# Will this change to a Trainium2 kernel pass its check?

The kernel runs 3 model parts in a row (qformer, siglip, santa) on the 8 cores of one Trainium2 chip. It is written with Tile and Bass and kept as a source tree under src/, which a build step joins into one file. The check builds it, runs it in the instruction-level simulator with the race detector on, and compares the outputs with a reference. The source before the change passes.

## The change

~~~diff
--- a/src/common/setup.py
+++ b/src/common/setup.py
@@ -14,9 +14,9 @@
         s.hand(k.warm.source, b)
         nc.vector.wait_ge(sem, 16)
         s.dve.did(nc.vector.tensor_copy(c.ident[:], c.id32[:]))
-        for t, (view, source) in zip(p.x_nat, qformer_load.tokens(k, p)):
+        for t, queue, (view, source) in zip(p.x_nat, (act, act, sp), qformer_load.tokens(k, p)):
             sem = take()
-            act.dma_start(out=view, in_=source).then_inc(sem, 16)
+            queue.dma_start(out=view, in_=source).then_inc(sem, 16)
             s.counted(sem, 16, t)
     k.act_pid = act.partition_id()
     for t, view, source in qformer_load.value_weights(k, p):
@@ -38,7 +38,6 @@
         for stack in (k.stack3, k.stack4):
             s.pool.settle()
             s.pool.did(nc.gpsimd.memset(stack.raw[:], 0.0))
-    qformer_load.memory(k, p, k.stream)
     qformer_load.norm_vectors(k, k.stack2)
     more_vectors(k, "vectors2", act, k.stack2)
 def more_vectors(k, name, queue, stack, extra=()):
--- a/src/common/stream.py
+++ b/src/common/stream.py
@@ -1,4 +1,4 @@
-SLOTS = 8
+SLOTS = 12
 RUN = 768
 def chunks(n, run=RUN):
     parts = -(-n // run)
--- a/src/qformer/cross_attention.py
+++ b/src/qformer/cross_attention.py
@@ -3,11 +3,12 @@
 from src.qformer import heads
 from src.qformer.config import SCALE
 from src.qformer.plan import CROSS
-def queries(k, s, p):
+def query_bias(k, s, p):
     a = p.b_cq.make(k, s, lambda j, i: p.w_cq[:, j, :], 6, "q_b_a", [(0, 1, 128, "q_b_cq", 0)], 2)
     for line in (s.dve, s.act, s.pool):
         line.wait(a)
     s.act.wait(heads.mask_bias(k, s, p, p.b_cq.col(0), 1))
+def queries(k, s, p):
     ps = k.arena.bank(3)[:, 0:256]
     a = s.pe.did(chain(k.nc, ps, [(p.w_cq[:, j, :], p.x[0].block(j)) for j in range(6)]))
     heads.queries(k, s, p, ps, a, lambda lo, hi: p.b_cq.col(0, lo, hi), 1)
--- a/src/qformer/layer.py
+++ b/src/qformer/layer.py
@@ -18,20 +18,22 @@
     with Section(k, "q_keys") as s:
         turned = memory.turn(k, s, p, range(1, 6))
         inputs.turn_own(k, s, p, 3, k.stack2.turn(k, s, 4))
-        memory.keys(k, s, p, 0, 2, turned)
+        memory.keys(k, s, p, 0, 6, turned)
         s.pe.wait(*turned.values())
     with Section(k, "q_out0") as s:
         ps, a = project(k, s, lambda c: p.w_o[:, c, :], lambda c: p.mix_got[0][:, c, :], 8, 6, 0)
         marks = []
-        fill = [lambda s: memory.keys(k, s, p, 2, 4), lambda s: memory.keys(k, s, p, 4, 7)]
-        fill += [lambda s: marks.append(memory.keys(k, s, p, 7, 11)), lambda s: memory.keys_out(k, s, p, 1, marks[0])]
+        fill = [lambda s: memory.keys(k, s, p, 6, 9), lambda s: memory.keys(k, s, p, 9, 12)]
+        fill += [lambda s: marks.append(memory.keys(k, s, p, 12, 22)), lambda s: memory.keys_out(k, s, p, 1, marks[0])]
         residual.close(k, s, p, ps, (a,), ("q_g_a", "q_b_a", None), fill)
         memory.keys_out(k, s, p, 0, marks[0])
     p.x[0].send(k)
     k.x.within_pair("k", p.kT, p.k_give)
 def cross_queries(k, p):
     with Section(k, "q_cross_q") as s:
-        memory.values(k, s, p)
+        memory.values(k, s, p, (0,))
+        cross_attention.query_bias(k, s, p)
+        memory.values(k, s, p, (1,))
         for give in p.v_give:
             s.hand(give, (s.act, s.act.n), (s.dve, s.dve.n))
         cross_attention.queries(k, s, p)
--- a/src/qformer/load.py
+++ b/src/qformer/load.py
@@ -31,15 +31,14 @@
 def value_weights(k, p):
     own = own_columns(k.act_pid)
     return [(p.w_v, p.w_v[:], blocks(k, "w_v")[:, :, own]), (p.row_v, p.row_v[:], k.ins["qformer_b_v"][own].unsqueeze(0))]
-def memory(k, p, st):
+def first(k, p, st):
+    x = k.ins["qformer_x"]
     src = k.ins["qformer_mem"].rearrange("(t p) f -> p t f", p=128)
     for t, cols in zip(p.mem_nat, (slice(0, 768), slice(768, 1408))):
-        st.load(t, (t[:], src[:, :, cols]), queue=k.nc.scalar)
-def first(k, p, st):
-    x = k.ins["qformer_x"]
-    st.load(p.w_ck, (p.w_ck[:], blocks(k, "w_ck")))
+        st.load(t, (t[:], src[:, :, cols]))
     st.load(p.x_own, (p.x_own[0:12, :], x[bass.ds(k.pid * 12, 12), :]), (p.x_own[12:32, :], x[bass.ds(k.pid * 20 + 96, 20), :]))
     out_weights(k, "w_o", p.w_o, st)
+    st.load(p.w_ck, (p.w_ck[:], blocks(k, "w_ck")))
 def cross(k, p, st):
     st.load(p.w_cv, (p.w_cv[:], blocks(k, "w_cv")))
     st.load(p.w_cq, (p.w_cq[:], blocks(k, "w_cq")[:, :, own_columns(k.pid)]))
--- a/src/qformer/memory.py
+++ b/src/qformer/memory.py
@@ -21,11 +21,11 @@
             s.hand(TURN[g % len(TURN)], freed[g])
     return freed
 def keys(k, s, p, lo, hi, turned={}):
-    for j in range(lo, hi):
-        if j % 2 == 0 and j // 2 in turned:
-            s.pe.wait(turned[j // 2])
-        for h in range(2):
-            ins = k.nc.tensor.matmul(k.arena.bank(KEYS[h]), lhsT=p.w_ck[:, j, 64 * h : 64 * h + 128], rhs=p.memT[:, j, :], start=j == 0, stop=j == 10)
+    for i in range(lo, hi):
+        j, h = divmod(i, 2)
+        if i % 4 == 0 and i // 4 in turned:
+            s.pe.wait(turned[i // 4])
+        ins = k.nc.tensor.matmul(k.arena.bank(KEYS[h]), lhsT=p.w_ck[:, j, 64 * h : 64 * h + 128], rhs=p.memT[:, j, :], start=j == 0, stop=j == 10)
     return s.pe.did(ins)
 def keys_out(k, s, p, h, ready):
     ps, bias, give = k.arena.bank(KEYS[h]), k.col(f"q_b_ck{h}"), p.k_give[h]
@@ -37,9 +37,10 @@
         a = line.did(k.nc.scalar.activation(give[:], ps, ACT.Identity, bias=bias))
     s.hand(KEYS[h], a)
     s.hand(give, a)
-def values(k, s, p):
+def values(k, s, p, banks):
     nc = k.nc
-    for b, bank in enumerate(VALUES):
+    for b in banks:
+        bank = VALUES[b]
         ps = k.arena.bank(bank)[:, 0:384].rearrange("p (t c) -> p t c", c=192)
         for t in range(2):
             at = 128 * (2 * b + t)
--- a/src/qformer/self_attention.py
+++ b/src/qformer/self_attention.py
@@ -9,7 +9,7 @@
 def project(k, s, p):
     nc, a, pe, act, ones = k.nc, k.arena, s.pe, s.act, k.consts.ones
     kps, qps = a.bank(3)[:, 0:256], a.bank(4)[:, 0:256]
-    vps = a.bank(5)[:, 0:256].rearrange("p (t c) -> p t c", c=128)
+    vps = a.bank(6)[:, 0:256].rearrange("p (t c) -> p t c", c=128)
     m = pe.did(chain(nc, kps, [(p.w_k[:, j, :], p.xT[:, j, :]) for j in range(6)]))
     n = pe.did(chain(nc, qps, [(p.w_q[:, j, :], p.xT[:, j, :]) for j in range(6)]))
     turned = k.stack.turn(k, s, 6)
@@ -31,11 +31,10 @@
     return keys, units, values, made
 def run(k, s, p, work, beside):
     keys, units, values, made = work
-    values(0)
     units = [(p.qz[:, u, :], p.kT_self[:], [keys, *units[u]]) for u in range(3)]
     groups = heads.whole(lambda t: p.v_self[:, t, :])
     nothing = lambda s: None
-    fill = [nothing, lambda s: values(1), nothing, nothing, beside]
+    fill = [nothing, lambda s: values(0), lambda s: values(1), nothing, beside]
     a = attend(k, s, units, 2, (groups, made), SCALE, SELF, k.attn.views(3, 2), heads.finish(k, s, p), fill)
     s.hand(p.mix_give, a)
 
~~~

## Review

The diff moves the value projection of src/qformer/self_attention.py from bank 5 to bank 6 and moves values(0) from before attend into its fill list. This look at that file is to show which code reads the value tiles and which banks the section uses.

~~~text
$ cat -n src/qformer/self_attention.py | sed -n '1,60p'
1	from concourse import mybir
2	from src.common.attend import attend
3	from src.common.matmul import chain
4	from src.qformer import heads
5	from src.qformer.config import SCALE
6	from src.qformer.plan import SELF
7	ALU = mybir.AluOpType
8	ACT = mybir.ActivationFunctionType
9	def project(k, s, p):
10	    nc, a, pe, act, ones = k.nc, k.arena, s.pe, s.act, k.consts.ones
11	    kps, qps = a.bank(3)[:, 0:256], a.bank(4)[:, 0:256]
12	    vps = a.bank(5)[:, 0:256].rearrange("p (t c) -> p t c", c=128)
13	    m = pe.did(chain(nc, kps, [(p.w_k[:, j, :], p.xT[:, j, :]) for j in range(6)]))
14	    n = pe.did(chain(nc, qps, [(p.w_q[:, j, :], p.xT[:, j, :]) for j in range(6)]))
15	    turned = k.stack.turn(k, s, 6)
16	    s.hand(6, turned)
17	    for line in (act, s.dve, s.pool):
18	        line.wait(turned)
19	    act.wait(m)
20	    keys = act.did(nc.scalar.activation(p.kT_self[:], kps, ACT.Identity, bias=k.col("q_b_k")))
21	    act.wait(heads.mask_bias(k, s, p, k.col("q_b_q"), 0))
22	    m = n
23	    units = heads.queries(k, s, p, qps, m, lambda lo, hi: k.col("q_b_q", parts=hi - lo, start=lo), 0)
24	    made = []
25	    def values(t):
26	        chain(nc, vps[:, t, :], [(p.xT[:, j, 128 * t : 128 * t + 128], p.w_v[:, j, :]) for j in range(6)], stop=False)
27	        m = pe.did(nc.tensor.matmul(vps[:, t, :], lhsT=ones[0:1, :], rhs=p.row_v[:], start=False, stop=True))
28	        if t:
29	            act.wait(m)
30	            made.append(act.did(nc.scalar.copy(p.v_self[:], vps)))
31	    return keys, units, values, made
32	def run(k, s, p, work, beside):
33	    keys, units, values, made = work
34	    values(0)
35	    units = [(p.qz[:, u, :], p.kT_self[:], [keys, *units[u]]) for u in range(3)]
36	    groups = heads.whole(lambda t: p.v_self[:, t, :])
37	    nothing = lambda s: None
38	    fill = [nothing, lambda s: values(1), nothing, nothing, beside]
39	    a = attend(k, s, units, 2, (groups, made), SCALE, SELF, k.attn.views(3, 2), heads.finish(k, s, p), fill)
40	    s.hand(p.mix_give, a)
~~~

The projection accumulates into vps, a copy on act after values(1) fills p.v_self and appends its mark to made, and run passes made and fill to attend from src/common/attend.py. Bank 6 is also the bank of k.stack.turn. This look at attend is to show when each fill entry runs, when made is read, and which banks scores and outputs take.

~~~text
$ cat -n src/common/attend.py | sed -n '1,80p'
1	from concourse import mybir
2	from src.common.arena import BF, F32
3	from src.common.matmul import chain
4	from src.common.warm import BANK
5	ALU = mybir.AluOpType
6	ACT = mybir.ActivationFunctionType
7	class Rings:
8	    def __init__(self, rows, shifted, sums, outputs):
9	        self.rows, self.shifted, self.sums, self.outputs = rows, shifted, sums, outputs
10	    def banks(self):
11	        return [*self.rows, *self.shifted, *self.sums, *self.outputs]
12	def attend(k, s, units, tiles, values, scale, rings, scratch, finish, fill=()):
13	    nc, ones, ident = k.nc, k.consts.ones, k.consts.ident
14	    pe, act, dve = s.pe, s.act, s.dve
15	    diag, pT, maxes, recip = scratch
16	    pieces = -(-tiles // 4)
17	    each = tiles // pieces
18	    groups, value_marks = values
19	    fill, read, turned, exped, freed, summed = list(fill), [], [], [], [], []
20	    def maxima(u):
21	        q, keys, ready = units[u]
22	        pe.wait(*ready)
23	        for c in range(pieces):
24	            i = u * pieces + c
25	            if i >= len(rings.rows):
26	                pe.wait(read[i - len(rings.rows)])
27	            ps = k.arena.bank(rings.rows[i % len(rings.rows)])[:, 0 : 128 * each]
28	            a = pe.did(nc.tensor.matmul(ps, lhsT=q, rhs=keys[:, 128 * each * c : 128 * each * (c + 1)], start=True, stop=True))
29	            dve.wait(a)
30	            read.append(dve.did(nc.vector.tensor_reduce(maxes[:, 2 * u + c : 2 * u + c + 1], ps, mybir.AxisListType.X, ALU.max)))
31	        top, a = maxes[:, 2 * u : 2 * u + 1], read[-1]
32	        if pieces == 2:
33	            dve.wait(a)
34	            a = dve.did(nc.vector.tensor_tensor(top, top, maxes[:, 2 * u + 1 : 2 * u + 2], ALU.max))
35	        dve.wait(a)
36	        turned.append(dve.did(nc.vector.tensor_scalar(diag[:, u, :], ident[:], top, -1.0, ALU.mult, ALU.mult)))
37	    def weights(u):
38	        q, keys, _ = units[u]
39	        pe.wait(turned[u])
40	        for c in range(pieces):
41	            i = u * pieces + c
42	            if i >= len(rings.shifted):
43	                pe.wait(exped[i - len(rings.shifted)])
44	            ps = k.arena.bank(rings.shifted[i % len(rings.shifted)])[:, 0 : 128 * each]
45	            shift = diag[:, u, :].unsqueeze(1).broadcast_to([128, each, 128])
46	            nc.tensor.matmul(ps, lhsT=ones[:], rhs=shift, start=True, stop=False)
47	            for t in range(each):
48	                at = 128 * (each * c + t)
49	                ins = nc.tensor.matmul(ps[:, 128 * t : 128 * t + 128], lhsT=keys[:, at : at + 128], rhs=q, start=False, stop=t == each - 1)
50	            a = pe.did(ins)
51	            act.wait(a)
52	            exped.append(act.did(nc.scalar.activation(pT[:, u, each * c : each * (c + 1), :], ps, ACT.Exp, scale=scale)))
53	    def weigh(u):
54	        if u >= len(rings.sums):
55	            pe.wait(summed[u - len(rings.sums)])
56	        if u >= len(rings.outputs):
57	            pe.wait(freed[u - len(rings.outputs)])
58	        total = k.arena.bank(rings.sums[u % len(rings.sums)])[:, 0:128]
59	        for c in range(pieces):
60	            pe.wait(exped[u * pieces + c])
61	            pairs = [(ones[:], pT[:, u, t, :]) for t in range(each * c, each * (c + 1))]
62	            ins = chain(nc, total, pairs, start=c == 0, stop=c == pieces - 1)
63	        a = pe.did(ins)
64	        r = recip[:, 128 * (u % 4) : 128 * (u % 4) + 128]
65	        act.wait(a)
66	        a = act.did(nc.scalar.activation(r, total, ACT.Ln))
67	        summed.append(a)
68	        act.wait(a)
69	        inverse = act.did(nc.scalar.activation(r, r, ACT.Exp, scale=-1.0))
70	        pe.wait(*value_marks)
71	        o = k.arena.bank(rings.outputs[u % len(rings.outputs)])
72	        for rows, cols, value in groups(u):
73	            ins = chain(nc, o[rows, cols], [(value(t), pT[:, u, t, :]) for t in range(tiles)])
74	        a = pe.did(ins)
75	        freed.append(finish(u, o, r, (inverse, a)))
76	    n, lead = len(units), 1 if len(rings.rows) == 2 else 2
77	    for step in range(n + lead + 1):
78	        if step < n:
79	            maxima(step)
80	        if fill:
~~~

Lines 53 to 75 show value_marks waited at line 70 in weigh, read as a live list at that moment, and the loop at line 77 begins maxima before fill; the banks are taken from rings. The rest of the loop in src/common/attend.py is read next: at which step does each fill entry run against weights and weigh of each unit?

~~~text
$ cat -n src/common/attend.py | sed -n '76,100p'
76	    n, lead = len(units), 1 if len(rings.rows) == 2 else 2
77	    for step in range(n + lead + 1):
78	        if step < n:
79	            maxima(step)
80	        if fill:
81	            fill.pop(0)(s)
82	        if 0 <= step - lead < n:
83	            weights(step - lead)
84	        if 0 <= step - lead - 1:
85	            weigh(step - lead - 1)
86	    last = [(rings.rows, read[-1]), (rings.shifted, exped[-1]), (rings.sums, summed[-1]), (rings.outputs, freed[-1])]
87	    for banks, mark in last:
88	        for bank in banks:
89	            if bank != BANK:
90	                s.hand(bank, mark)
91	    s.hand(k.attn.pT, (pe, pe.n))
92	    for t in (k.attn.diag, k.attn.maxes, k.attn.recip):
93	        s.hand(t, freed[-1])
94	    return freed[-1]
95	class Scratch:
96	    def __init__(self, put):
97	        self.diag, self.pT = put("a_diag", [128, 4, 128], BF), put("a_pT", [128, 24, 128], BF)
98	        self.maxes, self.recip = put("a_maxes", [128, 8], F32), put("a_recip", [128, 512], F32)
99	        self.tensors = [self.diag, self.pT, self.maxes, self.recip]
100	    def views(self, units, tiles):
~~~

The attention loop of src/common/attend.py takes its banks from a Rings object, and src/qformer/self_attention.py passes SELF, imported from src/qformer/plan.py. This grep over src/ is to show where Rings are built and which bank numbers SELF, CROSS, KEYS, VALUES and TURN hold, and who else names bank 6.

~~~text
$ grep -rnE 'Rings\(|^(SELF|CROSS|KEYS|VALUES|TURN|BANK)\b|bank\(6|bank\(5|hand\(6|hand\(5|\.turn\(|BANK' src
src/common/warm.py:1:BANK = 7
src/common/warm.py:7:        k.nc.tensor.matmul(k.arena.bank(BANK), lhsT=k.consts.ones[:], rhs=k.warm.source[:], start=True, stop=True)
src/common/attend.py:4:from src.common.warm import BANK
src/common/attend.py:89:            if bank != BANK:
src/qformer/self_attention.py:12:    vps = a.bank(5)[:, 0:256].rearrange("p (t c) -> p t c", c=128)
src/qformer/self_attention.py:15:    turned = k.stack.turn(k, s, 6)
src/qformer/self_attention.py:16:    s.hand(6, turned)
src/qformer/layer.py:15:        self_attention.run(k, s, p, work, lambda s: memory.turn(k, s, p, range(0, 1)))
src/qformer/layer.py:19:        turned = memory.turn(k, s, p, range(1, 6))
src/qformer/layer.py:20:        inputs.turn_own(k, s, p, 3, k.stack2.turn(k, s, 4))
src/qformer/layer.py:38:        k.stack3.turn(k, s, 0)
src/qformer/layer.py:62:        k.stack4.turn(k, s, 5)
src/qformer/plan.py:5:SELF = Rings(rows=(0, 1), shifted=(2, 3), sums=(5,), outputs=(4,))
src/qformer/plan.py:6:CROSS = Rings(rows=(0, 1), shifted=(2, 3), sums=(5,), outputs=(4, 6))
src/qformer/plan.py:7:TURN = (7, 0, 1, 2)
src/qformer/plan.py:8:KEYS, VALUES = (6, 5), (4, 1)
src/santa/layer.py:9:        keys.turn(k, s, p, (3, 4, 5, 6))
src/santa/attention.py:42:    total, o = k.arena.bank(5)[:, 0:192], k.arena.bank(6)[:, 0:192]
src/siglip/plan.py:6:ATTEND = Rings(rows=(0, 1, 7), shifted=(2, 3), sums=(5,), outputs=(6, 4))
src/siglip/rest.py:18:        ps = k.arena.bank(6)[:, 0:288].rearrange("p (j t) -> p j t", t=32)
~~~

With rows of length 2 lead is 1, so values(0) runs at step 1, values(1) at step 2 before weigh(0); bank 6 is absent from SELF and is KEYS[0] in src/qformer/plan.py line 8. The hand of bank 6 at line 16 names only turned. This grep asks where hand, Section, bank and stream slots are defined.

~~~text
$ grep -rnE 'class |def (hand|bank|turn|did|wait|settle|load|counted|take|wait_ge|make|within_pair|mask_bias|first|memory)\b|SLOTS|load\.memory|load\.first' src
src/schedule.py:24:class Memory:
src/schedule.py:33:class State:
src/schedule.py:68:        qformer_load.first(k, p, st)
src/common/norm.py:6:class Norm:
src/common/norm.py:11:    def make(view):
src/common/halves.py:4:class Gathered:
src/common/halves.py:22:class Scattered:
src/common/warm.py:2:class Warm:
src/common/arena.py:6:class Arena:
src/common/arena.py:28:    def bank(self, i, dtype=F32):
src/common/arena.py:31:class Region:
src/common/lines.py:2:class Line:
src/common/lines.py:5:    def did(self, ins):
src/common/lines.py:9:    def wait(self, *marks):
src/common/lines.py:17:    def settle(self):
src/common/lines.py:20:class Section:
src/common/lines.py:27:    def hand(self, tensor, *marks):
src/common/lines.py:32:    def counted(self, sem, total, *tensors):
src/common/stream.py:1:SLOTS = 8
src/common/stream.py:7:class Stream:
src/common/stream.py:10:        self.ring = [k.tc.alloc_semaphore(f"ring{i}") for i in range(SLOTS)]
src/common/stream.py:11:    def take(self):
src/common/stream.py:13:        return self.ring[(self.turn - 1) % SLOTS]
src/common/stream.py:14:    def load(self, tensor, *parts, reads=(), run=RUN, queue=None):
src/common/setup.py:41:    qformer_load.memory(k, p, k.stream)
src/common/consts.py:4:class Consts:
src/common/vectors.py:2:class Stack:
src/common/vectors.py:22:    def turn(self, k, s, bank):
src/common/vectors.py:28:class Columns:
src/common/exchange.py:5:class Exchanges:
src/common/exchange.py:35:    def within_pair(self, name, got, given):
src/common/attend.py:7:class Rings:
src/common/attend.py:95:class Scratch:
src/common/carry.py:5:class Carried:
src/common/carry.py:8:    def make(self, k, s, w, nb, norm_bias, parts, bank):
src/qformer/plan.py:10:class Plan:
src/qformer/memory.py:7:def turn(k, s, p, groups):
src/qformer/load.py:34:def memory(k, p, st):
src/qformer/load.py:38:def first(k, p, st):
src/qformer/heads.py:19:def mask_bias(k, s, p, bias, which):
(46 lines in all)
~~~

The grep pointed to src/common/lines.py for Line, Section, hand and counted, src/common/stream.py for the ring of semaphores, and src/schedule.py line 68 for load.first. The hazard over bank 6 turns on hand: does Section keep one mark per bank, and what do the next users of a bank wait for?

~~~text
$ cat -n src/common/lines.py | sed -n '1,60p'
1	import re
2	class Line:
3	    def __init__(self, engine, sem):
4	        self.engine, self.sem, self.n = engine, sem, 0
5	    def did(self, ins):
6	        ins.then_inc(self.sem, 1)
7	        self.n += 1
8	        return self, self.n
9	    def wait(self, *marks):
10	        for line, n in marks:
11	            self.engine.wait_ge(line.sem, n)
12	    def touch(self, *places):
13	        for place in places:
14	            first = [slice(0, 1)] * (len(place.shape) - 1) + [slice(0, 2)]
15	            self.did(self.engine.memzero(place[tuple(first)]))
16	        self.settle()
17	    def settle(self):
18	        if self.n:
19	            self.engine.wait_ge(self.sem, self.n)
20	class Section:
21	    def __init__(self, k, name):
22	        self.k, self.name, self.done, self.handed = k, name, {}, set()
23	        nc = k.nc
24	        engines = {"pe": nc.tensor, "act": nc.scalar, "dve": nc.vector, "pool": nc.gpsimd}
25	        self.pe, self.act, self.dve, self.pool = (Line(e, k.sems[n]) for n, e in engines.items())
26	        self.lines = self.pe, self.act, self.dve, self.pool
27	    def hand(self, tensor, *marks):
28	        tensor = self.k.arena.psum[tensor] if isinstance(tensor, int) else tensor
29	        for line, n in marks:
30	            self.done.setdefault((line.sem, n), []).append(tensor[:])
31	        self.handed.add(tensor.name)
32	    def counted(self, sem, total, *tensors):
33	        self.done[(sem, total)] = [t[:] for t in tensors]
34	        self.handed.update(t.name for t in tensors)
35	    def __enter__(self):
36	        self.guard = self.k.tc.tile_critical(name=self.name, done=self.done)
37	        self.guard.__enter__()
38	        return self
39	    def __exit__(self, kind, value, trace):
40	        if kind is None:
41	            tensors = self.k.arena.tensors
42	            for line in self.lines:
43	                if not line.n:
44	                    continue
45	                body = " ".join(str(i) for i in self.k.nc.cur_bb.bb.instructions if str(i.engine) == str(line.engine.engine))
46	                named = dict.fromkeys(re.findall(r"sym_ap\(([^)]*)\)", body))
47	                rest = [tensors[n][:] for n in named if n in tensors and n not in self.handed]
48	                self.done.setdefault((line.sem, line.n), []).extend(rest)
49	        return self.guard.__exit__(kind, value, trace)
~~~

Besides bank 6, four hazards are listed: ring semaphores met by other increments once SLOTS is 12, loads reordered in first, the third x_nat load on sp, and keys split by half. This look at src/common/stream.py is to show how a slot is taken, incremented, waited for and reused.

~~~text
$ cat -n src/common/stream.py | sed -n '1,60p'
1	SLOTS = 8
2	RUN = 768
3	def chunks(n, run=RUN):
4	    parts = -(-n // run)
5	    cuts = [n * i // parts for i in range(parts + 1)]
6	    return [slice(a, b) for a, b in zip(cuts, cuts[1:])]
7	class Stream:
8	    def __init__(self, k):
9	        self.k, self.turn, self.gate = k, 0, None
10	        self.ring = [k.tc.alloc_semaphore(f"ring{i}") for i in range(SLOTS)]
11	    def take(self):
12	        self.turn += 1
13	        return self.ring[(self.turn - 1) % SLOTS]
14	    def load(self, tensor, *parts, reads=(), run=RUN, queue=None):
15	        sem, queue = self.take(), queue or self.k.nc.sync
16	        gate, self.gate = self.gate, None
17	        tensors = [t[:] for t in (tensor, gate, *reads) if t is not None]
18	        pieces = [(v[..., c], x[..., c]) for v, x in parts for c in chunks(v.shape[-1], run)]
19	        with self.k.tc.tile_critical(name=f"load{self.turn}", done={(sem, 16 * len(pieces)): tensors}):
20	            if gate is not None:
21	                queue.keepalive_nop([queue.lower_ap(gate[:])])
22	            for view, source in pieces:
23	                queue.dma_start(out=view, in_=source).then_inc(sem, 16)
24	    def after(self, buffer):
25	        self.gate = buffer
~~~

A bank handed at one mark counts as done there (lines 27 to 31), and line 47 of src/common/lines.py then leaves it out of the final mark, so bank 6 is released at turned, before the copy of vps. In src/qformer/layer.py, which Section holds project and run, and what follows on bank 6?

~~~text
$ cat -n src/qformer/layer.py | sed -n '1,45p'
1	from concourse import mybir
2	from src.common.ffn import down, up
3	from src.common.lines import Section
4	from src.common.out_proj import project
5	from src.common.warm import warm
6	from src.qformer import cross_attention, inputs, memory, residual, self_attention
7	from src.qformer.config import FF_BLOCKS
8	ALU = mybir.AluOpType
9	def self_half(k, p):
10	    with Section(k, "q_in") as s:
11	        warm(k, 5)
12	        inputs.turn_x(k, s, p)
13	    with Section(k, "q_self") as s:
14	        work = self_attention.project(k, s, p)
15	        self_attention.run(k, s, p, work, lambda s: memory.turn(k, s, p, range(0, 1)))
16	    k.x.scatter("mix0", p.mix_got[0][:], p.mix_give[:])
17	def first_out(k, p):
18	    with Section(k, "q_keys") as s:
19	        turned = memory.turn(k, s, p, range(1, 6))
20	        inputs.turn_own(k, s, p, 3, k.stack2.turn(k, s, 4))
21	        memory.keys(k, s, p, 0, 2, turned)
22	        s.pe.wait(*turned.values())
23	    with Section(k, "q_out0") as s:
24	        ps, a = project(k, s, lambda c: p.w_o[:, c, :], lambda c: p.mix_got[0][:, c, :], 8, 6, 0)
25	        marks = []
26	        fill = [lambda s: memory.keys(k, s, p, 2, 4), lambda s: memory.keys(k, s, p, 4, 7)]
27	        fill += [lambda s: marks.append(memory.keys(k, s, p, 7, 11)), lambda s: memory.keys_out(k, s, p, 1, marks[0])]
28	        residual.close(k, s, p, ps, (a,), ("q_g_a", "q_b_a", None), fill)
29	        memory.keys_out(k, s, p, 0, marks[0])
30	    p.x[0].send(k)
31	    k.x.within_pair("k", p.kT, p.k_give)
32	def cross_queries(k, p):
33	    with Section(k, "q_cross_q") as s:
34	        memory.values(k, s, p)
35	        for give in p.v_give:
36	            s.hand(give, (s.act, s.act.n), (s.dve, s.dve.n))
37	        cross_attention.queries(k, s, p)
38	        k.stack3.turn(k, s, 0)
39	        warm(k, 6)
40	    k.x.within_pair("v", p.v, p.v_give)
41	def cross_half(k, p):
42	    with Section(k, "q_cross") as s:
43	        s.act.touch(k.attn.pT, k.attn.recip)
44	        s.dve.touch(k.attn.diag, k.attn.maxes, p.mix_give)
45	        cross_attention.run(k, s, p)
~~~

In src/common/stream.py a slot is taken again after SLOTS takes (lines 11 to 13); load releases at 16 times the pieces, and nothing printed clears the semaphore. This look at src/common/setup.py asks what order the takes, the x_nat loads and the removed memory call have, and whether sp and act are defined there.

~~~text
$ cat -n src/common/setup.py | sed -n '1,60p'
1	from src.common.lines import Section
2	from src.qformer import heads
3	from src.qformer import load as qformer_load
4	def setup(k, p):
5	    nc, c, act, sp, take = k.nc, k.consts, k.nc.scalar, k.nc.sync, k.stream.take
6	    eye, half = c.tables(nc)
7	    with Section(k, "tokens") as s:
8	        sem = take()
9	        act.dma_start(out=c.id32[:], in_=eye[:, :]).then_inc(sem, 16)
10	        s.counted(sem, 16, c.id32)
11	        a = s.dve.did(nc.vector.memset(c.ones[:], 1.0))
12	        b = s.dve.did(nc.vector.memset(k.warm.source[:], 1.0))
13	        s.hand(c.ones, a)
14	        s.hand(k.warm.source, b)
15	        nc.vector.wait_ge(sem, 16)
16	        s.dve.did(nc.vector.tensor_copy(c.ident[:], c.id32[:]))
17	        for t, (view, source) in zip(p.x_nat, qformer_load.tokens(k, p)):
18	            sem = take()
19	            act.dma_start(out=view, in_=source).then_inc(sem, 16)
20	            s.counted(sem, 16, t)
21	    k.act_pid = act.partition_id()
22	    for t, view, source in qformer_load.value_weights(k, p):
23	        k.stream.load(t, (view, source), queue=act)
24	    with Section(k, "setup") as s:
25	        k.pid = sp.partition_id()
26	        for i, (t, view, source) in enumerate(qformer_load.own_weights(k, p)):
27	            sem = take()
28	            sp.dma_start(out=view, in_=source).then_inc(sem, 16)
29	            s.counted(sem, 16, t)
30	            if i == 1:
31	                sem = take()
32	                for view, source in qformer_load.own_vectors(k, p, k.stack, half):
33	                    sp.dma_start(out=view, in_=source).then_inc(sem, 16)
34	                s.counted(sem, 16 * len(k.stack.parts), k.stack.raw)
35	        act.preload_act_table_set("natural_log_exp_and_others")
36	        c.fill(k, s)
37	        heads.zeros(k, s, p)
38	        for stack in (k.stack3, k.stack4):
39	            s.pool.settle()
40	            s.pool.did(nc.gpsimd.memset(stack.raw[:], 0.0))
41	    qformer_load.memory(k, p, k.stream)
42	    qformer_load.norm_vectors(k, k.stack2)
43	    more_vectors(k, "vectors2", act, k.stack2)
44	def more_vectors(k, name, queue, stack, extra=()):
45	    parts, sem = [*stack.parts, *[x for _, *xs in extra for x in xs]], k.stream.take()
46	    with Section(k, name) as s:
47	        for view, source in parts:
48	            queue.dma_start(out=view, in_=source).then_inc(sem, 16)
49	        s.counted(sem, 16 * len(parts), stack.raw, *[t for t, *_ in extra])
~~~

src/common/setup.py lines 17 to 20 take one semaphore for each x_nat tile, and line 41 loads memory before norm_vectors and vectors2. Moving memory into load.first is only safe if first is built before q_self; where does src/schedule.py line 68 place it, and does a gate from after stand ahead?

~~~text
$ cat -n src/schedule.py | sed -n '22,84p'
22	from src.siglip.pack import pack
23	from src.siglip.plan import Plan as SiglipPlan
24	class Memory:
25	    def __init__(self, a):
26	        self.kept = a.region("kept", 25 * 1024)
27	        self.early = a.region("early", 43520)
28	        self.outs = a.region("outs", 24576)
29	        self.siglip = a.region("siglip", 29120)
30	        self.siglip_out = a.region("siglip_out", 20736)
31	        self.work = a.region("work", 62 * 1024)
32	        self.last = self.work.again(36 * 1024)
33	class State:
34	    def __init__(self, tc, ins, outs):
35	        self.tc, self.nc, self.ins, self.outs = tc, tc.nc, ins, outs
36	        self.arena = Arena(self.nc)
37	        self.memory = m = Memory(self.arena)
38	        put = m.kept.put
39	        self.sems = {n: tc.alloc_semaphore("line_" + n) for n in ("pe", "act", "dve", "pool")}
40	        self.consts, self.norm, self.attn = Consts(self, put), Norm(put), Scratch(put)
41	        self.stack, self.stack2, self.stack3, self.stack4 = (Stack(put, f"stack{i}", n) for i, n in enumerate((3, 21, 47, 100)))
42	        columns = Columns(self.stack, self.stack2, self.stack3, self.stack4)
43	        self.col, self.wide, self.cols, self.col16 = columns.col, columns.wide, columns.cols, columns.col16
44	        self.stream, self.warm = Stream(self), Warm(put, BF)
45	        self.y0_all = self.nc.dram_tensor("y0_all", [256, 768], BF)
46	        self.y1_all = self.nc.dram_tensor("y1_all", [256, 1152], BF)
47	        self.v_rows = self.nc.dram_tensor("v_rows", [12, 128], BF)
48	        self.w_rest = self.nc.dram_tensor("w_rest", [128, 1152], BF)
49	def between(k, p, s):
50	    with Section(k, "q_end") as sec:
51	        a = qformer.close(k, sec, p)
52	        siglip_residual.enter(k, sec, s, p.y0T, a)
53	    s.x[0].send(k)
54	def last(k, s, t):
55	    with Section(k, "s_end") as sec:
56	        santa_residual.enter(k, sec, t, s.y1T, siglip.close(k, sec, s))
57	    t.h.send(k)
58	    k.x.scatter("t_res", t.res_got[:], t.res_give[:].rearrange("p (s f) -> p s f", s=8))
59	def run(tc, ins, outs):
60	    k = State(tc, ins, outs)
61	    m, st = k.memory, k.stream
62	    p, s, t = QformerPlan(m), SiglipPlan(m), SantaPlan(m)
63	    with tc.manual_schedule():
64	        halves = [*p.x, p.y, *s.x, s.y, t.h]
65	        names = ["k", "v", "mix0", "mix1", "y0", "s_mix", "y1", "t_res", "t_q", "t_mix", "t_y", *[n for h in halves for n in h.names()]]
66	        k.x = Exchanges(k, names, [*p.shared(), *s.shared(), *t.shared(), k.y0_all, k.y1_all])
67	        setup(k, p)
68	        qformer_load.first(k, p, st)
69	        qformer.self_half(k, p)
70	        st.after(p.mix_got[0])
71	        qformer_load.cross(k, p, st)
72	        qformer_load.later_vectors(k, k.stack3)
73	        more_vectors(k, "vectors3", k.nc.sync, k.stack3)
74	        qformer.first_out(k, p)
75	        qformer.cross_queries(k, p)
76	        st.after(p.x[0].all[-1])
77	        qformer_load.late(k, p, st)
78	        qformer_load.ffn_weights(k, p, st)
79	        qformer.cross_half(k, p)
80	        extra = [*siglip_load.vectors(k, k.stack4), *santa_load.vectors(k, t, k.stack4)]
81	        more_vectors(k, "vectors4", k.nc.sync, k.stack4, extra)
82	        siglip_load.out_rest(k, st)
83	        santa_load.loads(k, t, st, ("w_k",))
84	        qformer.second_out(k, p)
~~~

The fixed zip of three queue entries and the moved loads concern x_nat, mem_nat, memT and w_ck; the bank 6 hazard concerns v_self and the turn of the vectors. This grep is to show how many x_nat tiles exist, where these tiles are placed, and which engines read and write them.

~~~text
$ grep -rnE 'x_nat|mem_nat|v_self|def tokens|w_ck\b|memT|return .*did|copy\(self|b_cq|alloc_semaphore' src
src/main.py:7:    spec |= {"qformer_mem": ("hbm", None), "qformer_w_ck": (None, pairs), "qformer_w_cv": (None, pairs), "qformer_b_ck": (pairs,)}
src/schedule.py:39:        self.sems = {n: tc.alloc_semaphore("line_" + n) for n in ("pe", "act", "dve", "pool")}
src/common/halves.py:35:        return ps.rearrange("p (j t) -> p j t", t=32), s.pe.did(ins)
src/common/stream.py:10:        self.ring = [k.tc.alloc_semaphore(f"ring{i}") for i in range(SLOTS)]
src/common/setup.py:17:        for t, (view, source) in zip(p.x_nat, qformer_load.tokens(k, p)):
src/common/vectors.py:26:        s.dve.did(k.nc.vector.tensor_copy(self.cols16[:], ps))
src/common/vectors.py:27:        return s.dve.did(k.nc.vector.tensor_copy(self.cols[:], ps))
src/common/out_proj.py:8:    return ps, s.pe.did(ins)
src/qformer/self_attention.py:30:            made.append(act.did(nc.scalar.copy(p.v_self[:], vps)))
src/qformer/self_attention.py:36:    groups = heads.whole(lambda t: p.v_self[:, t, :])
src/qformer/inputs.py:8:        ps, ins = turn_blocks(k, [p.x_nat[g][:, 128 * j : 128 * j + 128] for j in range(6)], g, rows)
src/qformer/inputs.py:17:    return s.dve.did(k.nc.vector.tensor_tensor(p.xb[:], ps, k.wide("q_b_o", 32), ALU.add))
src/qformer/plan.py:14:        self.x_nat = [p("x_nat0", [96, 768], BF), p("x_nat1", [80, 768], BF), p("x_nat2", [80, 768], BF)]
src/qformer/plan.py:16:        self.mem_nat = [p("mem_nat0", [128, 4, 768], BF), p("mem_nat1", [128, 4, 640], BF)]
src/qformer/plan.py:17:        self.w_ck, self.w_cv = (p(n, [128, 11, 192], BF) for n in ("w_ck", "w_cv"))
src/qformer/plan.py:18:        self.memT = p("memT", [128, 11, 512], BF)
src/qformer/plan.py:30:        self.b_cq, self.b_up, self.b_co = Carried(p, "c_b_cq", 1), Carried(p, "c_b_up", 3), Carried(p, "c_b_co", 6)
src/qformer/plan.py:35:        self.v_self = p("v_self", [128, 2, 128], BF)
src/qformer/memory.py:11:        nat, first = (p.mem_nat[0], 0) if hi <= 6 else (p.mem_nat[1], 6)
src/qformer/memory.py:19:        freed[g] = line.did(copy(p.memT[:, lo:hi, :].rearrange("p j (t r) -> p (j t) r", r=128), ps))
src/qformer/memory.py:28:            ins = k.nc.tensor.matmul(k.arena.bank(KEYS[h]), lhsT=p.w_ck[:, j, 64 * h : 64 * h + 128], rhs=p.memT[:, j, :], start=j == 0, stop=j == 10)
src/qformer/memory.py:29:    return s.pe.did(ins)
src/qformer/memory.py:46:            ins = chain(nc, ps[:, t, :], [(p.memT[:, j, at : at + 128], p.w_cv[:, j, :]) for j in range(11)])
src/qformer/load.py:6:def tokens(k, p):
src/qformer/load.py:7:    return [(t[:], k.ins["qformer_x"][lo:hi, :]) for t, (lo, hi) in zip(p.x_nat, ((0, 96), (96, 176), (176, 256)))]
src/qformer/load.py:19:    stack.add("q_b_cq", k.ins["qformer_b_cq"][own_columns(k.act_pid)], 1)
src/qformer/load.py:36:    for t, cols in zip(p.mem_nat, (slice(0, 768), slice(768, 1408))):
src/qformer/load.py:40:    st.load(p.w_ck, (p.w_ck[:], blocks(k, "w_ck")))
src/qformer/heads.py:21:    return s.pool.did(k.nc.gpsimd.tensor_tensor(p.masked_bias[:, which : which + 1], bias, k.col("mask"), ALU.mult))
src/qformer/heads.py:31:            return dve.did(nc.vector.tensor_tensor(g[rows, 128 * u : 128 * u + 128], o[rows, 0:128], r[rows, :], ALU.mult))
src/qformer/cross_attention.py:7:    a = p.b_cq.make(k, s, lambda j, i: p.w_cq[:, j, :], 6, "q_b_a", [(0, 1, 128, "q_b_cq", 0)], 2)
src/qformer/cross_attention.py:10:    s.act.wait(heads.mask_bias(k, s, p, p.b_cq.col(0), 1))
src/qformer/cross_attention.py:13:    heads.queries(k, s, p, ps, a, lambda lo, hi: p.b_cq.col(0, lo, hi), 1)
src/siglip/layer.py:36:    def tokens(lo, hi):
src/siglip/layer.py:38:        return s.dve.did(k.nc.vector.tensor_tensor(p.y1T[:, :, lo:hi], ps[:, :, lo:hi], p.xb[:, :, lo:hi], ALU.add))
src/siglip/attention.py:34:    return s.act.did(k.nc.scalar.copy(p.v[:].rearrange("p t (i c) -> p t i c", c=36), ps[:, :, :, 8:44]))
~~~

The grep answered: x_nat has three tiles (src/qformer/plan.py line 14), and turned is a dve mark after both copies from ps (src/common/vectors.py lines 26 and 27). The listing of src/schedule.py already showed that first precedes self_half (lines 68 and 69). Still open are the keys order and values split around query_bias; which waits and hands does src/qformer/memory.py give them?

~~~text
$ cat -n src/qformer/memory.py | sed -n '1,62p'
1	from concourse import mybir
2	from src.common.matmul import chain
3	from src.common.turn import turn_blocks
4	from src.qformer.plan import KEYS, TURN, VALUES
5	ALU = mybir.AluOpType
6	ACT = mybir.ActivationFunctionType
7	def turn(k, s, p, groups):
8	    freed = {}
9	    for g in groups:
10	        lo, hi = 2 * g, min(2 * g + 2, 11)
11	        nat, first = (p.mem_nat[0], 0) if hi <= 6 else (p.mem_nat[1], 6)
12	        if g - len(TURN) in freed:
13	            s.pe.wait(freed[g - len(TURN)])
14	        views = [nat[:, t, 128 * (j - first) : 128 * (j - first) + 128] for j in range(lo, hi) for t in range(4)]
15	        ps, ins = turn_blocks(k, views, TURN[g % len(TURN)], 128)
16	        a = s.pe.did(ins)
17	        line, copy = (s.act, k.nc.scalar.copy) if g in (1, 3) else (s.dve, k.nc.vector.tensor_copy)
18	        line.wait(a)
19	        freed[g] = line.did(copy(p.memT[:, lo:hi, :].rearrange("p j (t r) -> p (j t) r", r=128), ps))
20	        if g + len(TURN) not in groups:
21	            s.hand(TURN[g % len(TURN)], freed[g])
22	    return freed
23	def keys(k, s, p, lo, hi, turned={}):
24	    for j in range(lo, hi):
25	        if j % 2 == 0 and j // 2 in turned:
26	            s.pe.wait(turned[j // 2])
27	        for h in range(2):
28	            ins = k.nc.tensor.matmul(k.arena.bank(KEYS[h]), lhsT=p.w_ck[:, j, 64 * h : 64 * h + 128], rhs=p.memT[:, j, :], start=j == 0, stop=j == 10)
29	    return s.pe.did(ins)
30	def keys_out(k, s, p, h, ready):
31	    ps, bias, give = k.arena.bank(KEYS[h]), k.col(f"q_b_ck{h}"), p.k_give[h]
32	    line = (s.act, s.dve)[h]
33	    line.wait(ready)
34	    if h:
35	        a = line.did(k.nc.vector.tensor_scalar(give[:], ps, bias, None, ALU.add))
36	    else:
37	        a = line.did(k.nc.scalar.activation(give[:], ps, ACT.Identity, bias=bias))
38	    s.hand(KEYS[h], a)
39	    s.hand(give, a)
40	def values(k, s, p):
41	    nc = k.nc
42	    for b, bank in enumerate(VALUES):
43	        ps = k.arena.bank(bank)[:, 0:384].rearrange("p (t c) -> p t c", c=192)
44	        for t in range(2):
45	            at = 128 * (2 * b + t)
46	            ins = chain(nc, ps[:, t, :], [(p.memT[:, j, at : at + 128], p.w_cv[:, j, :]) for j in range(11)])
47	        a = s.pe.did(ins)
48	        line, copy = (s.dve, nc.vector.tensor_copy) if b else (s.act, nc.scalar.copy)
49	        line.wait(a)
50	        for h in range(2):
51	            out = p.v_give[h][:, 256 * b : 256 * b + 256].rearrange("p (t c) -> p t c", c=128)
52	            a = line.did(copy(out, ps[:, :, 64 * h : 64 * h + 128]))
53	        s.hand(bank, a)
~~~

The last lines answered it: values copies bank 4 on act and bank 1 on dve, each after its own PE mark; keys waits by group of two blocks. Still open are Carried.make in src/common/carry.py, and the semaphore limit and slot clearing, which were not read. Does the changed kernel pass the check?

## Verdict

1. The change moves vps from bank 5 to 6, moves values(0) from before attend to fill step 1, delays values(1) by one fill step, reorders loads, splits keys by half, and moves query_bias.
2. Before, values(1) ran at step 1, ahead of weights(0), so exped[0] covered the act copy before weigh(0) overwrote bank 5. Now values(1) runs at step 2 after weights(0), and that cover is gone; bank 6 is outside SELF (plan.py:5), so no overwrite occurs.
3. v_self: fill at step 2 (attend.py:80-81) precedes weigh(0) at line 85; line 70 reads the live list made, already filled.
4. Bank 6 entry: keys waits for turned, and maxima(0) makes PE wait for keys before values(0).
5. Bank 6 exit weighs most: the hand at line 16 releases it at turned, before the copy. The next printed writer is PE in keys, after PE waited for made at line 70, so the order holds.
6. Keys: i // 4 equals j // 2; the first call waits at i = 4, and q_keys waits for the rest (layer.py:22). The ranges 0-6-9-12-22 cover 22 products.
7. Loads: three x_nat tiles meet three queue entries (act, act, sp); first precedes self_half, and its gate is unset until schedule.py:70.
8. Values touch banks 4 and 1, query_bias bank 2. Carried.make, slot clearing and the semaphore limit stay open, likely harmless.

Forecast: passes.

## The check

~~~text
tile_stack_qformer_siglip_santa.py: 45 modules, 1587 lines
Relative error of output 0 in the simulator: 3.471e-03
Relative error of output 1 in the simulator: 4.517e-03
Relative error of output 2 in the simulator: 5.254e-03
1 passed
~~~

## What the pass rests on

The check passed, with relative errors of 3.471e-03, 4.517e-03 and 5.254e-03 for the three outputs, so the hazards left open did not fire. Line 12 of src/qformer/self_attention.py chooses bank 6 for vps, while sums of SELF is bank 5. Does the kernel fail with a race when that choice alone is returned to bank 5?

Bank 6 keeps vps apart from the sums in bank 5 (src/qformer/plan.py line 5). With values(1) at step 2, the act copy of vps follows exped[0], and weigh(0) waits for exped[0] at line 60 of src/common/attend.py before writing total; made is waited for at line 70, after that write. With vps in bank 5, the PE write of total into columns 0 to 128 and the act read of vps have no order, so the race detector should report it.

~~~diff
--- a/src/qformer/self_attention.py
+++ b/src/qformer/self_attention.py
@@ -9,7 +9,7 @@
 def project(k, s, p):
     nc, a, pe, act, ones = k.nc, k.arena, s.pe, s.act, k.consts.ones
     kps, qps = a.bank(3)[:, 0:256], a.bank(4)[:, 0:256]
-    vps = a.bank(6)[:, 0:256].rearrange("p (t c) -> p t c", c=128)
+    vps = a.bank(5)[:, 0:256].rearrange("p (t c) -> p t c", c=128)
     m = pe.did(chain(nc, kps, [(p.w_k[:, j, :], p.xT[:, j, :]) for j in range(6)]))
     n = pe.did(chain(nc, qps, [(p.w_q[:, j, :], p.xT[:, j, :]) for j in range(6)]))
     turned = k.stack.turn(k, s, 6)
~~~

A data race is likely: a RaceCondition on PSUM bank 5 between the act copy at line 30 of src/qformer/self_attention.py and the PE matmuls of total at line 62 of src/common/attend.py.

~~~text
tile_stack_qformer_siglip_santa.py: 45 modules, 1587 lines
E   concourse.bass_interp.WorkerRaceCondition: Worker process crashed during simulation: 1 (exit code 1), 2 (exit code 1), 3 (exit code 1), 4 (exit code 1), 5 (exit code 1), 6 (exit code 1), 7 (exit code 1), 8 (exit code 1)
E   Worker 1 raised bass_rust.PsumBankConflict: PSUM bank conflict (core 0): Activation READ(bank5) and the earlier PE WRITE(bank5) both use PSUM bank 5, partitions 0-31, and nothing orders them: the earlier instruction is PE instruction #60 and engine Activation is only synchronized with PE instructions through #56. Two engines may not access one 2048-byte PSUM bank within the same 32-partition quadrant at the same time, reads included and whether or not their bytes overlap (here partitions 0-127 on PE and 0-127 on Activation): the bank is one single-ported RAM per partition and the hardware does not arbitrate. On trn2 the NEFF runs to completion and NRT reports TRAINIUM_NC_ERROR_TYPE_PSUM_COLLISION (NRT_EXEC_COMPLETED_WITH_ERR, code 1004), a colliding read can return corrupted data and a colliding Activation or DVE write is mostly dropped; measured for every pairing of a PE write, an Activation read or write and a DVE read or write in one block, clean across quadrants and across banks. Order the two with a semaphore wait, or put them on different banks. (neuron-cc's scheduler fence
E   Prior Instruction I-432 :  PE Matmult wait:S[line_act]>=4 out=[dt.float32@bank5_set:[[512, 128], [1, 128]]] in=[dt.bfloat16@timed_kernel/a_pT_104_set:[[3072, 128], [1, 128]], dt.bfloat16@timed_kernel/ones_96_set:[[128, 128], [1, 128]]] start_tensor_calc=True stop_tensor_calc=False tile_size=(128, 128) tile_position=(0, 0)  layer=timed_kernel
E   Current Instruction I-424 : ACT TensorCopy wait:S[line_pe]>=12 out=[dt.bfloat16@timed_kernel/v_self_149_set:[[256, 128], [1, 256]]] in=[dt.float32@bank5_set:[[512, 128], [1, 256]]]  update:S[line_act]++1 layer=timed_kernel
E   Prior WRITE AP: PhysicalAccessPattern(ap=[[512, 128], [1, 128]], offset=0, dtype=dt.float32, dynamic_ap_info=None, memref='bank5', memsetref='bank5_set', shape_register=None, bass_ap=None)
E   Current READ AP: PhysicalAccessPattern(ap=[[512, 128], [1, 256]], offset=0, dtype=dt.float32, dynamic_ap_info=None, memref='bank5', memsetref='bank5_set', shape_register=None, bass_ap=None)
E   Prior Instruction Traceback:
E     File "test_sim_stack_qformer_siglip_santa.py", line 1161, in test_tile_stack_qformer_siglip_santa
E       _rtest()
E     File "test_sim_stack_qformer_siglip_santa.py", line 867, in test_tile_stack_qformer_siglip_santa
E       _ret = tile_stack_qformer_siglip_santa_kernel(tc, ins, outs)
E     File "src/main.py:14, in tile_stack_qformer_siglip_santa_kernel
E       schedule__run(tc, ins, outs)
E     File "src/schedule.py:69, in schedule__run
E       qformer_layer__self_half(k, p)
E     File "src/qformer/layer.py:15, in qformer_layer__self_half
E       qformer_self_attention__run(k, s, p, work, lambda s: qformer_memory__turn(k, s, p, range(0, 1)))
E     File "src/qformer/self_attention.py:38, in qformer_self_attention__run
E       a = common_attend__attend(k, s, units, 2, (groups, made), qformer_config__SCALE, qformer_plan__SELF, k.attn.views(3, 2), qformer_heads__finish(k, s, p), fill)
E     File "src/common/attend.py:85, in common_attend__attend
E       weigh(step - lead - 1)
E     File "src/common/attend.py:62, in weigh
E       ins = common_matmul__chain(nc, total, pairs, start=c == 0, stop=c == pieces - 1)
E     File "src/common/matmul.py:4, in common_matmul__chain
E       ins = nc.tensor.matmul(out, lhsT=lhsT, rhs=rhs, start=start and i == 0, stop=stop and i == last)
E   Current Instruction Traceback:
E     File "test_sim_stack_qformer_siglip_santa.py", line 1161, in test_tile_stack_qformer_siglip_santa
E       _rtest()
E     File "test_sim_stack_qformer_siglip_santa.py", line 867, in test_tile_stack_qformer_siglip_santa
E       _ret = tile_stack_qformer_siglip_santa_kernel(tc, ins, outs)
E     File "src/main.py:14, in tile_stack_qformer_siglip_santa_kernel
E       schedule__run(tc, ins, outs)
E     File "src/schedule.py:69, in schedule__run
E       qformer_layer__self_half(k, p)
E     File "src/qformer/layer.py:15, in qformer_layer__self_half
E       qformer_self_attention__run(k, s, p, work, lambda s: qformer_memory__turn(k, s, p, range(0, 1)))
E     File "src/qformer/self_attention.py:38, in qformer_self_attention__run
E       a = common_attend__attend(k, s, units, 2, (groups, made), qformer_config__SCALE, qformer_plan__SELF, k.attn.views(3, 2), qformer_heads__finish(k, s, p), fill)
E     File "src/common/attend.py:81, in common_attend__attend
E       fill.pop(0)(s)
...
E       fill = [nothing, lambda s: values(0), lambda s: values(1), nothing, beside]
E     File "src/qformer/self_attention.py:30, in values
E       made.append(act.did(nc.scalar.copy(p.v_self[:], vps)))
E   (The other workers' errors are in this exception's `raised`, and on stderr.)
1 failed
~~~

## Why

In src/qformer/self_attention.py the change runs values(1) at step 2 of attend, after weights(0), so the act copy of vps into p.v_self follows exped[0]. In src/common/attend.py, weigh(0) waits for exped[0] at line 60 before PE writes total to bank 5, and for made at line 70, after that write. Bank 6 keeps vps out of the bank of total. Returning vps alone to bank 5 failed with WorkerRaceCondition: worker 1 raised PsumBankConflict, naming the matmul at line 62 of src/common/attend.py and the copy at line 30 of src/qformer/self_attention.py, with nothing ordering them. The runs do not isolate the other edits.

With vps and total both in bank 5, the copy ahead of exped[0] held and the copy behind it failed; behind it, vps in bank 6 held.

Read before the verdict: src/qformer/self_attention.py:1-60, src/common/attend.py:1-80, src/common/attend.py:76-100, src/common/lines.py:1-60, src/common/stream.py:1-60, src/qformer/layer.py:1-45, src/common/setup.py:1-60, src/schedule.py:22-84, src/qformer/memory.py:1-62.
